# Will this change to a Trainium2 kernel pass its check?

The kernel runs 3 model parts in a row (gemma, jetmoe, whisper) on the 8 cores of one Trainium2 chip. It is written with Tile and Bass and kept as a source tree under src/, which a build step joins into one file. The check builds it, runs it in the instruction-level simulator with the race detector on, and compares the outputs with a reference. The source before the change passes.

## The change

~~~diff
--- a/src/common/plan.py
+++ b/src/common/plan.py
@@ -51,7 +51,7 @@
 DOWN_BANKS = ((0, 3), (3, 3), (6, 3), (9, 3), (12, 2), (14, 2))
 CUT_BANKS = ({"vector": 0, "scalar": 1}, {"vector": 2, "scalar": 3}, {"vector": 4}, {"scalar": 5})
 TURN_BANKS = ((6, 7), (6, 7), (0, 1), (4, 5))
-SUM_BANKS = ({"vector": 2, "scalar": 3}, {"vector": 6, "scalar": 7}, {"vector": 6}, {"scalar": 7})
+SUM_BANKS = ({"vector": 2, "scalar": 3}, {"vector": 6, "scalar": 7}, {"vector": 0}, {"scalar": 1})
 WHISPER_BANKS = {
     "b_qkv": 2, "columns": 5,
     "x_own": 3, "hT": (7, 5), "qk": 6, "v": 7, "qk_turned": 5, "qkc_turned": 7,
--- a/src/jetmoe/order.py
+++ b/src/jetmoe/order.py
@@ -7,7 +7,7 @@
 from src.common.plan import JETMOE
 from src.common.program import Layer
 from src.jetmoe.combine import collect, copy_sums, finish_sums, hand_on, send_rows, start_sums, store
-from src.jetmoe.config import BATCHES, BLOCKS_BEFORE, D, E, ND, OWN, TB
+from src.jetmoe.config import BATCHES, BLOCKS_BEFORE, D, E, N_GROUPS, ND, OWN, TB
 from src.jetmoe.dispatch import (
     evacuate_gathered, gather_tile, norm_scales, slot_scales, slot_scales_prepare, sum_squares, transpose_half,
 )
@@ -108,14 +108,16 @@
     k.rows_sent = k.ex.last_send
     yield
     k.ex.announce(shared)
+    for g in range(N_GROUPS):
+        start_sums(k, g)
     for i, groups in enumerate(BATCHES):
-        for g in groups:
-            start_sums(k, g)
         k.ex.announce(rows[i])
         for g in groups:
             finish_sums(k, g)
             copy_sums(k, g)
         hand_on(k, i)
+    k.handed_on = k.ex.last_send
+    yield
     k.ex.settle()
 def fallback(k):
     flag = k.nc.values_load(k.flag[:], min_val=0, max_val=N_CORES * E + E)
--- a/src/schedule.py
+++ b/src/schedule.py
@@ -48,6 +48,8 @@
     run(head, 1)
     run(tail, 1)
     head.send(j.rows_sent)
+    run(tail, 1)
+    head.send(j.handed_on)
     run(tail)
     run(head)
     jetmoe.fallback(j)
--- a/src/whisper/cross_kv.py
+++ b/src/whisper/cross_kv.py
@@ -4,7 +4,7 @@
 from src.common.plan import KV_BANKS
 from src.whisper.config import HF, NF, NK
 from src.whisper.vectors import vector_units
-ON_ACT = (1, 2)
+ON_ACT = (0,)
 def conflicts(pending, name):
     return pending[0] == "T" and name[0] != "T" and pending[1] == name[1]
 def kv_units(k):
--- a/src/whisper/loads.py
+++ b/src/whisper/loads.py
@@ -1,21 +1,21 @@
 from src.common.base import P
 from src.common.stream import in_steps, row, runs, tiles_of, whole
 from src.whisper.config import CW, D, IN_FLIGHT, LAST, LATE_IN_FLIGHT, NC, NF, NK, NM, UP
-def vectors(k):
-    k.space.lay(k, "first", rowsA=[2, D], b_qkv=[1, 3, CW], b_ck=[1, 320])
+def vectors(k, own):
+    k.space.lay(k, "first", rowsA=[2, D], b_qkv=[1, 3, CW], w_qkv=(3, own), b_ck=[1, 320])
     k.space.lay(k, "first", rowsB=[4, D], rowsO=[3, CW], b_cv=[1, 320], b_cq=[1, CW], b_up=[1, UP])
     def rows(tile, names):
         return [tile], [(tile[n : n + 1], row(k.ins[s][:])) for n, s in enumerate(names.split())]
     qkv = [k.b_qkv], [(k.b_qkv[:, n], row(k.ins["b_" + s][:])) for n, s in enumerate("qkv")]
-    first = [rows(k.rowsA, "g_a b_a"), qkv, rows(k.b_ck, "b_ck")]
     rest = [rows(k.rowsB, "g_c b_c g_m b_m"), rows(k.rowsO, "b_o b_co b_down")]
-    return first, [*rest, rows(k.b_cv, "b_cv"), rows(k.b_cq, "b_cq"), rows(k.b_up, "b_up")]
+    rest += [rows(k.b_cv, "b_cv"), rows(k.b_cq, "b_cq"), rows(k.b_up, "b_up")]
+    return [rows(k.rowsA, "g_a b_a"), qkv], rows(k.b_ck, "b_ck"), rest
 def load_early(k):
     ins = k.ins
     heads, own = (2, [P, 5, 320]), [P, NK, CW]
-    first, rest = vectors(k)
+    first, bias_k, rest = vectors(k, own)
     k.mem = [k.tile("first", "mem0", [P, D])]
-    k.space.lay(k, "first", w_ck=heads, w_qkv=(3, own))
+    k.space.lay(k, "first", w_ck=heads)
     k.mem += [k.tile("first", f"mem{f}", [P, D]) for f in range(1, NF)]
     k.space.lay(k, "first", w_cv=heads, w_cq=own)
     k.space.lay(k, "first", w_oO=[P, NC, CW], w_oC=[P, 2, CW])
@@ -26,14 +26,17 @@
         return k.mem[f], memr[:, f]
     def halves(tiles, src):
         return [(t, src[:, 5 * n : 5 * n + 5]) for n, t in enumerate(tiles)]
-    w_q, w_k, w_v = [(w, runs(ins["w_" + s], NK)) for w, s in zip(k.w_qkv, "qkv")]
+    w_qkv = [(w, runs(ins["w_" + s], NK)) for w, s in zip(k.w_qkv, "qkv")]
     mid = ins["w_o"][:, :].rearrange("(i r) c -> i r c", r=320)[:, 128:192].rearrange("i (s q) c -> i s (q c)", q=2)
     w_o = [([k.w_oO], [(k.w_oO[:, 0::2], wo[0:128]), (k.w_oO[:, 1::2], wo[192:320])])]
     w_o += [([k.w_oC], [(k.w_oC[:].rearrange("p q c -> p (q c)"), mid)])]
     w_cq = (k.w_cq, runs(ins["w_cq"], NK))
-    k.stream.load("whisper_k", [*first, *(whole(*load) for load in (mem(0), *halves(k.w_ck, wck)))])
-    k.frame_loads = [*(whole(*load) for load in (mem(1), mem(2), w_q, w_k, w_v)), *w_o, *rest]
+    k.stream.load("whisper_qkv", [*first, *(whole(*load) for load in w_qkv)])
+    k.k_loads = [bias_k, *(whole(*load) for load in (mem(0), *halves(k.w_ck, wck)))]
+    k.frame_loads = [*(whole(*load) for load in (mem(1), mem(2))), *w_o, *rest]
     k.next_loads = [whole(*load) for load in (mem(3), mem(4), mem(5), w_cq, *halves(k.w_cv, wcv))]
+def load_k(k, after):
+    k.stream.load("whisper_k", k.k_loads, after=after)
 def load_frames(k, after):
     k.stream.load("whisper_frames", k.frame_loads, after=after)
 def load_next(k):
--- a/src/whisper/order.py
+++ b/src/whisper/order.py
@@ -14,7 +14,7 @@
 from src.whisper.cross_query import (
     cross_q, cross_q_products, cross_q_tiles, cross_qc_tile, fold_cq, spread_cq, swap_cq,
 )
-from src.whisper.loads import load_early, load_frames, load_last, load_late, load_next
+from src.whisper.loads import load_early, load_frames, load_k, load_last, load_late, load_next
 from src.whisper.mlp import exchange_partials, final_residual, fold_up, gather_output, mlp, reduce_columns
 from src.whisper.plan import core_registers, remote_tiles
 from src.whisper.project import co_projection, o_projection, residual, residual_columns
@@ -36,24 +36,24 @@
     k.remote = remote_tiles(k)
     load_early(k)
     rows_sent = yield
-    load_frames(k, rows_sent)
+    load_k(k, rows_sent)
     k.nc.scalar.preload_act_table_set("natural_log_exp_and_others")
     make_zeros(k, "first")
-    keep_warm(k, 9, 7)
     core_registers(k)
     constants(k)
     k.background = Background(k, kv_units(k), conflicts)
     k.lnA, out = feature_columns(k, k.rowsA, "early", "lnA", "columns", F32)
     out()
     qkv_bias(k)
+    keep_warm(k, 5, 7)
     k.ex = Exchange(k.net, [tile[:] for tile in k.remote], sends=20, lanes=1, tally=True)
+    handed_on = yield
+    load_frames(k, handed_on)
     k.ex.everyone(k.hello[:], k.second[:], repeat="R p q -> S (R p) q")
-    k.background.run("T00 T01 k_bias K00a K01a K00b K01b")
+    k.background.run("T00 T01 k_bias")
     k.background.settle()
     yield
     k.ex.settle()
-    k.background.run("T10 T11 T20 K10 K11")
-    k.background.settle()
 def connect(k, handed):
     (x,) = handed.columns(D)
     k.x = x[0:T, :]
@@ -64,7 +64,7 @@
     ln1_normalize(k)
     load_late(k, after=k.mark["x"])
     ln1_transpose(k)
-    warm(4, 4)
+    run("K00 K01")
     out = residual_columns(k)
     project_qkv(k, 0)
     project_qkv(k, 1)
@@ -75,11 +75,11 @@
     drip(k)
     project_qkv(k, 2)
     self_transposes(k)
-    run("M0 T21")
+    run("T10 T11 T20")
     self_scores(k, 0)
     self_scores(k, 1)
     evacuate_v(k)
-    run("T30 K20 K21 T31")
+    run("K10 K11 M0 T21")
     warm(1, 0)
     self_softmax(k, 0)
     self_softmax(k, 1)
@@ -88,12 +88,12 @@
     self_mix(k, (0, 1))
     gather_mixO(k)
     drip(k)
-    run("T40")
+    run("T30 K20 K21")
     self_transposes_c(k)
-    run("K30")
+    run("T31 T40")
     self_scores(k, 2)
     self_softmax(k, 2)
-    run("K31")
+    run("K30")
     self_mix_transpose(k, (2,))
     warm(1, 4)
     self_mix(k, (2,))
@@ -103,7 +103,7 @@
     run = k.background.run
     row_tables(k)
     late_constants(k)
-    run("own")
+    run("own K31")
     k.background.settle()
     k.res1 = residual(k, k.xb, 4, 0, "res1")
     o_projection(k, lambda: run("T41 M2"), lambda: run("norms"))
--- a/src/whisper/vectors.py
+++ b/src/whisper/vectors.py
@@ -63,7 +63,7 @@
             nc.tensor.matmul(ps[:, n : n + 1], lhsT=k.b_ck[:, 192 * n : 192 * n + 128], rhs=one, start=True, stop=True)
         for lo in (0, 64):
             nc.tensor.matmul(ps[lo : lo + 64, 2:3], lhsT=k.b_ck[:, 128:192], rhs=one, start=True, stop=True)
-        return lambda: copy(nc, "vector", k.b_ckf[:], ps[:])
+        return lambda: copy(nc, "scalar", k.b_ckf[:], ps[:])
     def norms():
         k.lnB, out = feature_columns(k, k.rowsB, "work", "lnB", bank())
         return out
~~~

## Review

The change moves whisper loads and units, and splits the generators in schedule.py with a new mark handed_on. The first look is at src/schedule.py: in which order do the two generators of jetmoe and whisper run, and where does each stop?

~~~text
$ cat -n src/schedule.py | sed -n '1,75p'
1	from src.common.steps import run
2	from src.gemma import order as gemma
3	from src.jetmoe import order as jetmoe
4	from src.whisper import order as whisper
5	def run_layers(program):
6	    with program.tc.manual_schedule():
7	        g, j, w = gemma.Gemma(program), jetmoe.Jetmoe(program), whisper.Whisper(program)
8	        gemma.attention(g)
9	        gemma.first_group(g)
10	        gemma_to_jetmoe(g, j)
11	        jetmoe.before_routed(j)
12	        jetmoe.routed(j)
13	        jetmoe_to_whisper(j, w)
14	        whisper.self_attention(w)
15	        whisper.self_output(w)
16	        whisper.cross_attention(w)
17	        whisper.cross_mixing(w)
18	        whisper.cross_output(w, stores=lambda: jetmoe.collected(j))
19	def gemma_to_jetmoe(g, j):
20	    mlp, tail = gemma.other_groups(g), gemma.output(g, first=jetmoe.D)
21	    run(mlp, 1)
22	    jetmoe.begin(j)
23	    run(mlp)
24	    jetmoe.route(j, 0)
25	    run(tail, 1)
26	    jetmoe.prefetch(j, after=g.hidden_sent)
27	    jetmoe.receive(j, gemma.handed(g))
28	    for t in range(3):
29	        run(tail, 1)
30	        if t == 0:
31	            jetmoe.load_routed(j, 1)
32	        else:
33	            jetmoe.route(j, t)
34	    run(tail, 1)
35	    jetmoe.tile_ahead(j, 0, between=lambda: run(tail, 1))
36	    jetmoe.tile_ahead(j, 1)
37	    run(tail, 1)
38	    jetmoe.load_routed(j, 2, after=g.last_sum)
39	    jetmoe.last_tiles(j)
40	    run(tail)
41	    jetmoe.connect(j)
42	    for t in range(4):
43	        gemma.store(g, t)
44	    jetmoe.load_shared_down(j)
45	    jetmoe.load_routed(j, 3)
46	def jetmoe_to_whisper(j, w):
47	    head, tail = whisper.prepare(w), jetmoe.combine(j)
48	    run(head, 1)
49	    run(tail, 1)
50	    head.send(j.rows_sent)
51	    run(tail)
52	    run(head)
53	    jetmoe.fallback(j)
54	    whisper.connect(w, jetmoe.handed(j))
55	    jetmoe.open_root(j)
56	    w.drips += jetmoe.collections(j)
~~~

Lines 46 to 56 of src/schedule.py show head and tail as generators: tail stops once after rows_sent, then head gets it, and the change adds a second stop with handed_on. Hazard one is banks 0, 1, 2, 3, 6 and 7 shared at once. Who else is placed in these banks in src/common/plan.py?

~~~text
$ cat -n src/common/plan.py | sed -n '1,80p'
1	from src.common.arena import check_apart
2	CONST = (210688, 2304)
3	GEMMA = {
4	    "h2": (0, 18432),
5	    "hid0": (18432, 18432),
6	    "hid1": (36864, 18432),
7	    "hid2": (55296, 18432),
8	    "hid3": (73728, 18432),
9	    "wo": (92160, 9216),
10	    "wr": (101376, 9216),
11	    "w0": (110592, 24576),
12	    "w1": (135168, 24576),
13	    "w2": (159744, 24576),
14	    "keep": (184320, 26368),
15	}
16	GEMMA_Y = (162176, 18432)
17	JETMOE = {
18	    "ring": (0, 90112),
19	    "hs_all": (90112, 11264),
20	    "mine2": (105472, 1024),
21	    "mine0": (159744, 1536),
22	    "xT": (110592, 16384),
23	    "recv": (126976, 8192),
24	    "rows": (135168, 8064),
25	    "ws": (143232, 11264),
26	    "early": (154496, 5248),
27	    "x": (162176, 18432),
28	    "late": (180608, 3712),
29	    "keep": (184320, 23808),
30	    "next": (208128, 2560),
31	}
32	DENSE = {"w": (110592, 24576), "hid": (143232, 11264), "x": (188416, 19712)}
33	WHISPER = {
34	    "remote": (0, 32768),
35	    "first": (32768, 57344),
36	    "memT": (90112, 15360),
37	    "late": (106496, 28672),
38	    "early": (135168, 8064),
39	    "wide": (143232, 15744),
40	    "work": (180608, 27520),
41	    "x": (208128, 2560),
42	}
43	GEMMA_BANKS = {
44	    "xT": (0, 1, 6), "rot": 7, "k": 2, "v": 3, "q": (4, 5),
45	    "scores": 6, "turned": 1, "mix": 7,
46	    "gain": (2, 3), "y": (2, 3), "row_y": 1, "row_x": 1, "sum_y": 0, "sum_x": 6, "x1T": 0, "r2": 6,
47	    "w_gate": (4, 2), "w_up": (5, 3),
48	    "w_gate_piped": (0, 2, 4), "w_up_piped": (1, 3, 5),
49	    "y2": (6, 5), "row_z": (0, 0, 0, 1), "sum_z": (7, 2, 7, 0),
50	}
51	DOWN_BANKS = ((0, 3), (3, 3), (6, 3), (9, 3), (12, 2), (14, 2))
52	CUT_BANKS = ({"vector": 0, "scalar": 1}, {"vector": 2, "scalar": 3}, {"vector": 4}, {"scalar": 5})
53	TURN_BANKS = ((6, 7), (6, 7), (0, 1), (4, 5))
54	SUM_BANKS = ({"vector": 2, "scalar": 3}, {"vector": 6, "scalar": 7}, {"vector": 6}, {"scalar": 7})
55	WHISPER_BANKS = {
56	    "b_qkv": 2, "columns": 5,
57	    "x_own": 3, "hT": (7, 5), "qk": 6, "v": 7, "qk_turned": 5, "qkc_turned": 7,
58	    "self_scores": (6, 5, 7), "self_P": 6, "self_mix": 5,
59	    "project": (5, 6), "gram": 7,
60	    "memT": (0, 1),
61	    "cq_rows": 0, "cq_gb": 5, "cq": 7, "cq_turned": 7, "cqc": 5,
62	    "scores": (0, 3), "P": (0, 1, 3, 4), "norm": 0, "mix": 2, "mix_c": 5,
63	    "up_gb": 4, "x2_turned": 7, "up": (0, 1, 2, 3, 4), "ln3": 6, "down": (7, 5, 0), "reduce": 4,
64	}
65	KV_BANKS = [2, 3, 4]
66	KV_BANKS_BESIDE_SCORES = [6, 7]
67	check_apart([JETMOE[r] for r in ("ws", "early", "late")], [GEMMA[r] for r in ("hid0", "h2", "wo")])
68	check_apart([WHISPER[r] for r in ("first", "memT", "early")], [JETMOE[r] for r in ("recv", "ws", "keep")])
69	check_apart([JETMOE[r] for r in ("mine0", "mine2")], [*DENSE.values(), *(WHISPER[r] for r in WHISPER)])
70	check_apart([WHISPER[r] for r in ("remote", "first", "memT", "early")], DENSE.values())
71	check_apart([JETMOE["x"], JETMOE["next"]], [*DENSE.values(), *(WHISPER[r] for r in WHISPER if r != "x")])
72	assert GEMMA_Y == JETMOE["x"] and JETMOE["next"] == WHISPER["x"]
~~~

Hazard two is the order of the background units K and T against the self attention of whisper. In src/whisper/order.py, where do the prepare, connect and self_attention functions run units and use banks?

~~~text
$ cat -n src/whisper/order.py | sed -n '24,103p'
24	)
25	from src.whisper.vectors import constants, feature_columns, late_constants, more_constants, qkv_bias, row_tables
26	class Whisper(Layer):
27	    def __init__(self, program):
28	        super().__init__(program, "whisper", Space(program.arena, "whisper", WHISPER, WHISPER_BANKS))
29	        self.mark = {}
30	        self.oT = None
31	        self.drips = []
32	def drip(k, n=1):
33	    for _ in range(min(n, len(k.drips))):
34	        k.drips.pop(0)()
35	def prepare(k):
36	    k.remote = remote_tiles(k)
37	    load_early(k)
38	    rows_sent = yield
39	    load_frames(k, rows_sent)
40	    k.nc.scalar.preload_act_table_set("natural_log_exp_and_others")
41	    make_zeros(k, "first")
42	    keep_warm(k, 9, 7)
43	    core_registers(k)
44	    constants(k)
45	    k.background = Background(k, kv_units(k), conflicts)
46	    k.lnA, out = feature_columns(k, k.rowsA, "early", "lnA", "columns", F32)
47	    out()
48	    qkv_bias(k)
49	    k.ex = Exchange(k.net, [tile[:] for tile in k.remote], sends=20, lanes=1, tally=True)
50	    k.ex.everyone(k.hello[:], k.second[:], repeat="R p q -> S (R p) q")
51	    k.background.run("T00 T01 k_bias K00a K01a K00b K01b")
52	    k.background.settle()
53	    yield
54	    k.ex.settle()
55	    k.background.run("T10 T11 T20 K10 K11")
56	    k.background.settle()
57	def connect(k, handed):
58	    (x,) = handed.columns(D)
59	    k.x = x[0:T, :]
60	    k.nc.scalar.preload_act_table_set("natural_log_exp_and_others")
61	    load_next(k)
62	def self_attention(k):
63	    run, warm = k.background.run, partial(keep_warm, k)
64	    ln1_normalize(k)
65	    load_late(k, after=k.mark["x"])
66	    ln1_transpose(k)
67	    warm(4, 4)
68	    out = residual_columns(k)
69	    project_qkv(k, 0)
70	    project_qkv(k, 1)
71	    out()
72	    more_constants(k)
73	    evacuate_qk(k)
74	    swap_c(k)
75	    drip(k)
76	    project_qkv(k, 2)
77	    self_transposes(k)
78	    run("M0 T21")
79	    self_scores(k, 0)
80	    self_scores(k, 1)
81	    evacuate_v(k)
82	    run("T30 K20 K21 T31")
83	    warm(1, 0)
84	    self_softmax(k, 0)
85	    self_softmax(k, 1)
86	    self_mix_transpose(k, (0, 1))
87	    warm(1, 0)
88	    self_mix(k, (0, 1))
89	    gather_mixO(k)
90	    drip(k)
91	    run("T40")
92	    self_transposes_c(k)
93	    run("K30")
94	    self_scores(k, 2)
95	    self_softmax(k, 2)
96	    run("K31")
97	    self_mix_transpose(k, (2,))
98	    warm(1, 4)
99	    self_mix(k, (2,))
100	    gather_mixC(k)
101	    drip(k, 2)
102	def self_output(k):
103	    run = k.background.run
~~~

For hazard two the unit code matters too. In src/whisper/cross_kv.py, which banks, engines and tiles do T and K units use, and what does ON_ACT decide?

~~~text
$ cat -n src/whisper/cross_kv.py | sed -n '1,80p'
1	from src.common.base import ALU, BF16, F32, P, ts
2	from src.common.evacuate import copy, shifted
3	from src.common.matmul import accumulate, turn
4	from src.common.plan import KV_BANKS
5	from src.whisper.config import HF, NF, NK
6	from src.whisper.vectors import vector_units
7	ON_ACT = (1, 2)
8	def conflicts(pending, name):
9	    return pending[0] == "T" and name[0] != "T" and pending[1] == name[1]
10	def kv_units(k):
11	    nc = k.nc
12	    k.space.lay(k, "memT", memT=[P, NK, HF])
13	    k.space.lay(k, "remote", kn=[P, 2 * HF], kco=[P, HF], vn=[P, NF, 320])
14	    k.space.lay(k, "remote", F32, b_ckf=[P, 3])
15	    k.kv_banks = list(KV_BANKS)
16	    def bank():
17	        k.kv_banks.append(k.kv_banks.pop(0))
18	        return k.kv_banks[-1]
19	    def frames(f):
20	        return slice(128 * f, 128 * f + 128)
21	    def transpose(f, half):
22	        def unit():
23	            pt = k.bank("memT", [P, 5, 128], BF16, turn=half)
24	            blocks = [k.mem[f][:, 5 * half + a :: NK] for a in range(5)]
25	            k.last = turn(nc, [pt[:, a, :] for a in range(5)], blocks, k.const.ident)
26	            dst = k.memT[:, 5 * half : 5 * half + 5, frames(f)]
27	            return lambda: copy(nc, "scalar" if half or f in ON_ACT else "vector", dst, pt[:])
28	        return unit
29	    def k_heads(f, n):
30	        cell = {}
31	        dst, bias = k.kn[:, HF * n + 128 * f : HF * n + 128 * f + 128], k.b_ckf[:, n : n + 1]
32	        cols = slice(192 * n, 192 * n + 128)
33	        def multiply(half):
34	            pairs = [(k.w_ck[half][:, a, cols], k.memT[:, 5 * half + a, frames(f)]) for a in range(5)]
35	            k.last = accumulate(nc, cell["ps"][:], pairs, start=half == 0, stop=half == 1)
36	        def first():
37	            cell["ps"] = k.bank(bank(), [P, 128])
38	            multiply(0)
39	        def second():
40	            multiply(1)
41	            return lambda: shifted(nc, "scalar" if n or f in ON_ACT else "vector", dst, cell["ps"][:], bias)
42	        def whole():
43	            first()
44	            return second()
45	        return first, second, whole
46	    def k_middle(f):
47	        def unit():
48	            ps = k.bank(bank(), [P, 128])
49	            for a in range(NK):
50	                for b in range(2):
51	                    nc.tensor.matmul(
52	                        ps[ts(b, 64), :], lhsT=k.w_ck[a // 5][:, a % 5, 128:192], rhs=k.memT[:, a, frames(f + b)],
53	                        start=a == 0, stop=a == NK - 1,
54	                    )
55	            def out():
56	                for b in range(2):
57	                    shifted(nc, "scalar", k.kco[0:64, frames(f + b)], ps[ts(b, 64), :], k.b_ckf[ts(b, 64), 2:3])
58	            return out
59	        return unit
60	    def v_frames(f):
61	        cell = {}
62	        def multiply(half):
63	            pairs = [(k.memT[:, 5 * half + a, frames(f)], k.w_cv[half][:, a, :]) for a in range(5)]
64	            k.last = accumulate(nc, cell["ps"][:], pairs, start=half == 0, stop=half == 1)
65	        def first():
66	            cell["ps"] = k.bank(bank(), [P, 320])
67	            multiply(0)
68	        def second():
69	            ps = cell["ps"]
70	            multiply(1)
71	            return lambda: nc.vector.tensor_tensor(out=k.vn[:, f, :], in0=ps[:], in1=k.b_cvb[:], op=ALU.add)
72	        return [first, second]
73	    k_bias, norms, own, v_bias = vector_units(k, bank)
74	    units = dict(k_bias=k_bias, norms=norms, own=own, v_bias=v_bias)
75	    for f in range(NF):
76	        v = v_frames(f)
77	        for n in range(2):
78	            units[f"T{f}{n}"] = transpose(f, n)
79	            for part, unit in zip(("a", "b", ""), k_heads(f, n)):
80	                units[f"K{f}{n}{part}"] = unit
~~~

The units of cross_kv.py that call bank() share a rotating list that starts as banks 2, 3 and 4; the T units take the role memT, banks 0 and 1. The T, K and M units pass their copies back as closures. The unit lists run through Background with a conflicts rule. In src/common/steps.py, when are pending outputs emitted, and what raises?

~~~text
$ cat -n src/common/steps.py | sed -n '1,50p'
1	def run(steps, count=None):
2	    while count is None or count > 0:
3	        try:
4	            next(steps)
5	        except StopIteration:
6	            return
7	        if count is not None:
8	            count -= 1
9	def play(*steps):
10	    for step in steps:
11	        if callable(step):
12	            step()
13	        elif isinstance(step, tuple):
14	            run(*step)
15	        else:
16	            run(step)
17	class Background:
18	    def __init__(self, k, units, conflicts):
19	        self.k, self.units, self.conflicts = k, units, conflicts
20	        self.copy_out, self.pending, self.loads = None, "", []
21	    def run(self, names, load=1):
22	        for name in names.split():
23	            assert not (self.pending and self.conflicts(self.pending, name)), (self.pending, name)
24	            copy_out = self.units.pop(name)()
25	            self.settle()
26	            self.copy_out, self.pending = copy_out, name
27	            for _ in range(min(load, len(self.loads))):
28	                self.loads.pop(0)(self.k.last)
29	    def settle(self):
30	        if self.copy_out:
31	            self.copy_out()
32	        self.copy_out, self.pending = None, ""
33	    def load_rest(self, instruction):
34	        while self.loads:
35	            self.loads.pop(0)(instruction)
~~~

steps.py shows that a unit's copy is emitted only at the next unit or settle. Counting bank() calls (k_bias 2, K00 3, K01 4, K10 2, K11 3, M0 4, K20 2, K21 3, K30 4), K30 is pending in bank 4 when warm(1, 4) of order.py comes. In src/common/matmul.py, what does keep_warm place and write?

~~~text
$ cat -n src/common/matmul.py | sed -n '1,60p'
1	from src.common.base import BF16, P
2	from src.common.evacuate import copy
3	def accumulate(nc, out, pairs, start=True, stop=True, raises=None, **how):
4	    pairs = list(pairs)
5	    for n, (lhsT, rhs) in enumerate(pairs):
6	        last = nc.tensor.matmul(out, lhsT, rhs, start=start and n == 0, stop=stop and n == len(pairs) - 1, **how)
7	        if raises is not None:
8	            raises[0].signal(last, *(raises[1] if n == len(pairs) - 1 else ()))
9	    return last
10	def accumulate_in_parts(nc, out, pairs, cuts):
11	    pairs, last = list(pairs), None
12	    for n, (lhsT, rhs) in enumerate(pairs):
13	        if n in cuts:
14	            yield last
15	        last = nc.tensor.matmul(out, lhsT, rhs, start=n == 0, stop=n == len(pairs) - 1)
16	def multiply_used(nc, out, lhsT, rhs, register, whole, **how):
17	    if not whole:
18	        out, rhs = out.shape_from_register(register), rhs.shape_from_register(register)
19	    return nc.tensor.matmul(out, lhsT, rhs, skip_group_check=True, **how)
20	def turn(nc, outs, blocks, ident, raises=None):
21	    for n, (out, block) in enumerate(zip(outs, blocks)):
22	        rows = block.shape[0]
23	        last = nc.tensor.transpose(out, block, ident[0:rows, 0:rows])
24	        if raises is not None:
25	            raises[0].signal(last, *(raises[1] if n == len(outs) - 1 else ()))
26	    return last
27	def multiply_out(k, engine, out, role, pairs, turns=0):
28	    ps = k.bank(role, list(out.shape), turn=turns)
29	    last = accumulate(k.nc, ps[:], pairs)
30	    copy(k.nc, engine, out, ps[:])
31	    return last
32	def turn_out(k, engine, out, role, blocks, turns=0):
33	    ps = k.bank(role, list(out.shape), BF16, turn=turns)
34	    turn(k.nc, [ps[:, n, :] for n in range(len(blocks))], blocks, k.const.ident)
35	    copy(k.nc, engine, out, ps[:])
36	def spread_row(nc, out, row, const):
37	    return nc.tensor.matmul(out, const.ones[0:1, 0 : out.shape[0]], row, start=True, stop=True)
38	def make_zeros(k, region, columns=512):
39	    k.zeros = k.tile(region, "zeros", [P, columns])
40	    k.nc.vector.memset(k.zeros[:], 0.0)
41	def keep_warm(k, n, bank):
42	    columns = k.zeros.shape[1]
43	    ps = k.bank(bank, [P, columns])
44	    for _ in range(n):
45	        k.nc.tensor.matmul(ps[:], k.zeros[:, 0:P], k.zeros[:], start=True, stop=True)
~~~

keep_warm takes a new tile of the given bank and writes all of its columns, as matmul.py lines 41 to 45 show. The rotation holds only if no other code touches the list between prepare and K30: which lines name kv_banks or call bank()?

~~~text
$ grep -rnE 'kv_banks|bank\(bank|, bank\(\)\)' src
src/whisper/cross_kv.py:15:    k.kv_banks = list(KV_BANKS)
src/whisper/cross_kv.py:17:        k.kv_banks.append(k.kv_banks.pop(0))
src/whisper/cross_kv.py:18:        return k.kv_banks[-1]
src/whisper/cross_kv.py:37:            cell["ps"] = k.bank(bank(), [P, 128])
src/whisper/cross_kv.py:48:            ps = k.bank(bank(), [P, 128])
src/whisper/cross_kv.py:66:            cell["ps"] = k.bank(bank(), [P, 320])
src/whisper/order.py:131:    k.kv_banks[:] = KV_BANKS_BESIDE_SCORES
src/whisper/vectors.py:50:    ps = k.bank(bank, [P, NK, n])
src/whisper/vectors.py:60:        ps = k.bank(bank(), [P, 3])
src/whisper/vectors.py:68:        k.lnB, out = feature_columns(k, k.rowsB, "work", "lnB", bank())
src/whisper/vectors.py:71:        ps = k.bank(bank(), [80, 2, 7])
src/whisper/vectors.py:80:        ps = k.bank(bank(), [P, 320])
src/common/matmul.py:43:    ps = k.bank(bank, [P, columns])
src/common/norms.py:24:    ps = k.bank(bank, [1, P], turn=turn)
src/common/norms.py:30:    ps = k.bank(bank, [P, 1], turn=turn)
src/common/norms.py:37:    gram = k.bank(bank, [tokens, tokens + 1])
~~~

The whole rotation list is closed: order.py line 131 alone resets it. The displaced tile's fate still needs the docs. This grep asks which docs page states when an offset tile waits for the users of the one under it.

~~~text
$ grep -rnE 'offset=N|pool\.tile\(.*offset|manual_schedule|DeadlockE|TileRelease|release_tile' docs
(library or docs, not printed)
~~~

The grep pointed to docs/trainium-docs/programming-models/02-tile.md lines 29 to 56, and line 184 on manual schedules. What do lines 44 to 72 say of a late reader of the older tile?

~~~text
$ cat -n docs/trainium-docs/programming-models/02-tile.md | sed -n '44,76p'
(library or docs, not printed)
~~~

Line 184 of the same page names the program order in a manual region. What do lines 180 to 215 state about a cycle between that order and the waits of tiles?

~~~text
$ cat -n docs/trainium-docs/programming-models/02-tile.md | sed -n '180,215p'
(library or docs, not printed)
~~~

Page 02-tile.md says that the first write of a tile placed with offset= is held back until tiles written before it on the same bytes are no longer used, and that a manual schedule fails to compile with a deadlock if an instruction needs a slot that is freed only by a later instruction of its own engine. The pending copy of K30 in bank 4 is then emitted at run("own K31"). Where are self_mix, gather_mixC and self_mix_transpose defined?

~~~text
$ grep -rnE 'def (self_mix|self_mix_transpose|gather_mixC|self_scores|self_softmax|self_transposes|self_transposes_c|evacuate_v|project_qkv|ln1_transpose|residual_columns|shifted|late_constants|row_tables)\b' src
src/whisper/project.py:7:def residual_columns(k):
src/whisper/vectors.py:26:def late_constants(k):
src/whisper/vectors.py:30:def row_tables(k):
src/whisper/self_attn.py:20:def ln1_transpose(k):
src/whisper/self_attn.py:30:def project_qkv(k, n):
src/whisper/self_attn.py:39:def evacuate_v(k):
src/whisper/self_attn.py:47:def self_transposes(k):
src/whisper/self_attn.py:50:def self_transposes_c(k):
src/whisper/self_attn.py:57:def self_scores(k, h):
src/whisper/self_attn.py:70:def self_softmax(k, h):
src/whisper/self_attn.py:74:def self_mix_transpose(k, heads):
src/whisper/self_attn.py:77:def self_mix(k, heads):
src/whisper/self_attn.py:93:def gather_mixC(k):
src/common/evacuate.py:17:def shifted(nc, engine, out, src, bias):
~~~

K30 (f 3, n 0, outside ON_ACT) copies on vector. The tail of self_mix decides the cycle: which engine copies mixC after the product that follows warm(1, 4) on the tensor engine?

~~~text
$ cat -n src/whisper/self_attn.py | sed -n '86,108p'
86	        copy(nc, "vector", k.mixO[0:64, :], mo[0:64, 0, :])
87	        copy(nc, "scalar", k.mixO[64:128, :], mo[64:128, 1, :])
88	    else:
89	        k.mixC = k.tile("work", "mixC", [32, T])
90	        multiply_out(k, "vector", k.mixC[:], "self_mix", [(k.v[:, bass.ds(k.c_at, 32)], k.sPT[:, 0, :])])
91	def gather_mixO(k):
92	    k.ex.gather(k.MO[:], k.mixO[:])
93	def gather_mixC(k):
94	    k.ex.everyone(k.MC[:], k.mixC[:], repeat="R (s q) t -> S (R s) q t", sizes=dict(s=16, q=2))
~~~

Line 90 of src/whisper/self_attn.py answers the question: vector copies mixC. The open question for the check is whether the wait of warm(1, 4) on the pending K30 copy closes a cycle.

## Verdict

1. The change moves K31 from before warm(1, 4) in src/whisper/order.py to run("own K31") in self_output.
2. steps.py emits a unit's copy only at the next unit or settle. Before, K31 emitted K30's copy ahead of warm(1, 4).
3. The rotation over banks 2, 3, 4 gives k_bias 2, K00 3, K01 4, K10 2, K11 3, M0 4, K20 2, K21 3, K30 4; the grep shows one later reset, at order.py line 131. K30 is thus pending in bank 4 when keep_warm (matmul.py lines 41 to 45) writes a new tile there.
4. Per 02-tile.md line 48 that first write waits for K30's last use, the vector copy (ON_ACT is (0,)), which is emitted after unit own.
5. Ahead of it on vector stands the mixC copy (self_attn.py line 90), which waits for a tensor product written after warm(1, 4). manual_schedule fixes both orders, so the cycle closes.
6. Sums in banks 0, 1, 2, 3, 6, 7: T00, in bank 0 of memT (plan.py line 60), starts after hand_on; in those lines no conflict shows. warm(1, 0) meets T21 in bank 1.
7. Still open: queue order of the split loads, the w_qkv places in first over the jetmoe ring, routed's CUT and TURN banks, and the send counts. The cycle weighs most, at build time.

Forecast: deadlock.

## The check

~~~text
tile_stack_gemma_jetmoe_whisper.py: 50 modules, 3112 lines
E   concourse.bass_interp.DeadlockException: Deadlock detected!
E   Tile whisper_4_178_8938 (needed by I-8939, InstMatmult from src/common/matmul.py:45) is waiting for a slot of tag 'offset=8192 bytes=2048 bufs=1 align_bytes=32' of pool 'psum' (bufs=1); all of that tag's slots are held by whisper_4_176_8922.
E   If the tiles on a line above must be live at the same time, raise bufs= for their tag or give some of them another tag.
E   If tiles on the same bytes must be live at the same time, give one of them other bytes, for example with offset= or a larger ring window.
Core 0 deadlocked waiting for tile slot whisper_4_178_8938 (space=PSUM, bytes=262144, tag=Some("offset=8192 bytes=2048 bufs=1 align_bytes=32_psum_98")) in I-8939
(cores stuck: [0]; every core's waits and its program are in check.log)
1 failed
~~~

## Finding the cause

The check stopped at the build: whisper_4_178_8938, needed by the matmul of matmul.py line 45, waits for offset 8192, held by whisper_4_176_8922. Offset 8192 over 2048 bytes is bank 4. Open question: does a warm-up in bank 2, whose K20 copy is long emitted, remove the cycle?

The message names a tile of keep_warm (src/common/matmul.py line 45) in PSUM bank 4, waiting for whisper_4_176_8922, which by the rotation of cross_kv.py lines 15 to 18 is the tile of K30. The change moved K31 from before warm(1, 4) in self_attention to run("own K31") in self_output, so Background no longer emits K30's copy before the warm-up. The warm-up on the tensor engine waits for that vector copy; the copy stands in vector order after the mixC copy of self_attn.py line 90; the mixC copy waits for a product that follows the warm-up on the tensor engine. The cycle cannot be ordered inside manual_schedule. Bank 2 last held K20, whose copy is emitted when K21 runs, and own takes bank 2 only later.

~~~diff
--- a/src/whisper/order.py
+++ b/src/whisper/order.py
@@ -95,7 +95,7 @@
     self_softmax(k, 2)
     run("K30")
     self_mix_transpose(k, (2,))
-    warm(1, 4)
+    warm(1, 2)
     self_mix(k, (2,))
     gather_mixC(k)
     drip(k, 2)
~~~

The build should get past the slot wait, since the warm-up then overwrites a bank whose reader is already written earlier, and K31 stays after own. The kernel likely passes; the split load order and the banks of the early sums were not followed to the end, so a second fault is possible.

~~~text
tile_stack_gemma_jetmoe_whisper.py: 50 modules, 3112 lines
Relative error of output 0 in the simulator: 7.891e-03
Relative error of output 1 in the simulator: 8.938e-03
Relative error of output 2 in the simulator: 1.003e-02
1 passed
~~~

## Why

The change moved K31 in src/whisper/order.py from before warm(1, 4) to run("own K31") in self_output. Background in src/common/steps.py writes a unit's copy at the next unit or settle, so K30's vector copy out of PSUM bank 4 came after that warm-up. The warm-up's matmul needed bank 4, held until that copy; the copy stood on vector behind the mixC copy of src/whisper/self_attn.py line 90, whose product followed the warm-up on the tensor engine. The build stopped there, naming offset 8192, which is bank 4. With only warm(1, 4) changed to warm(1, 2), the check passed.

In these runs the build failed with this warm-up written ahead of the pending copy out of its bank, and the check passed with that bank's last copy written first.

Read before the verdict: src/schedule.py:1-75, src/common/plan.py:1-80, src/whisper/order.py:24-103, src/whisper/cross_kv.py:1-80, src/common/steps.py:1-50, src/common/matmul.py:1-60, docs/trainium-docs/programming-models/02-tile.md:44-76, docs/trainium-docs/programming-models/02-tile.md:180-215, src/whisper/self_attn.py:86-108.
